# Will this change to a Trainium2 kernel pass its check?

The kernel runs 3 model parts in a row (beit, qwen317, starcoder3) on the 8 cores of one Trainium2 chip. It is written with Tile and Bass and kept as a source tree under src/, which a build step joins into one file. The check builds it, runs it in the instruction-level simulator with the race detector on, and compares the outputs with a reference. The source before the change passes.

## The change

~~~diff
--- a/src/beit/attention.py
+++ b/src/beit/attention.py
@@ -12,11 +12,11 @@
     nc.tensor.wait_ge(s.cp, 4)
     landed(k, nc.tensor, "bpos", "bo_w")
 def score(k, w, u, m, e):
-    nc, s, t, rows = k.nc, k.s, k.t, slice(64 * e, 64 * e + 64)
+    nc, s, t = k.nc, k.s, k.t
     nc.tensor.wait_ge(s.fw[w % 2], 2 * (w // 2))
     for a, b in ((0, 512), (512, 640)):
         bank = wide(k, w)[:, a:b]
-        nc.tensor.matmul(bank, t.bqkt[rows, 0, m * 128:m * 128 + 128], t.bqkt[rows, 1, a:b], start=True, stop=False)
+        nc.tensor.matmul(bank, t.bqkt[:, e, m * 128:m * 128 + 128], t.bqkt[:, 2, a:b], start=True, stop=False)
         nc.tensor.matmul(bank, t.flip[:], t.bpos[:, e, 512 - 128 * m + a:512 - 128 * m + b], start=False, stop=True).then_inc(s.pw, 1)
     peak(k, u, w, 640, probs(k, u))
 def probs(k, u):
@@ -68,7 +68,8 @@
             for e in range(2):
                 weigh(k, row + 2 + e, w + e, probs(k, row + 2 + e))
         last = first + 2 * live
-        warm(k, last, 5 if i < 0 else 2)
+        if i < 1:
+            warm(k, last, 2 - 3 * i)
         if behind:
             m = order[i - 1]
             project(k, last, m, n)
--- a/src/beit/mlp.py
+++ b/src/beit/mlp.py
@@ -30,9 +30,11 @@
     landed(k, nc.tensor, "bup_w")
     nc.tensor.wait_ge(s.fn[n % 4], n // 4)
     accumulate(k, narrow(k, n), lambda j: t.bhall[:, m * 128:m * 128 + 128, j], lambda j: t.bup_w[:, j, :], 8, t.brow[:]).then_inc(s.pn, 1)
+    return at._replace(n=n + 1)
+def activate(k, i, n):
+    nc, s = k.nc, k.s
     nc.scalar.wait_ge(s.pn, n + 1)
-    nc.scalar.activation(t.bhr[:, at.hid % 2, :], narrow(k, n), AF.Gelu_apprx_tanh).then_inc(s.fn[n % 4], 1)
-    return at._replace(n=n + 1, hid=at.hid + 1)
+    nc.scalar.activation(k.t.bhr[:, i % 2, :], narrow(k, n), AF.Gelu_apprx_tanh).then_inc(s.fn[n % 4], 1)
 def turn(k, at, i, made):
     n = at.n
     k.nc.tensor.wait_ge(k.s.fn[made % 4], made // 4 + 1)
--- a/src/beit/plan.py
+++ b/src/beit/plan.py
@@ -15,11 +15,13 @@
     *stack(arena.ACTS + 20_480, 1, 1, ("bpts", [128, 2, 640], BF), ("bmix", [128, 128], BF)),
     *stack(arena.ACTS + 24_576, 0, 3, ("bpart", [128, 5, 1024], BF)),
     *stack(arena.ACTS + 34_816, 0, 4, ("bxt", [128, 80, 8], F32), ("bhs", [128, 80, 8], BF)),
-    *stack(arena.ACTS + 38_656, 0, 1, ("bqkv", [128, 5, 384], BF), ("bqkt", [128, 2, 640], BF), ("bpos", [128, 2, 1152], BF), ("bp", [128, 2, 2, 640], BF)),
+    *stack(arena.ACTS + 38_656, 0, 1, ("bqkv", [128, 5, 384], BF), ("bqkt", [128, 3, 640], BF), ("bpos", [128, 2, 1152], BF), ("bp", [128, 2, 2, 640], BF)),
     *stack(arena.ACTS + 38_656, 2, 3, ("bhr", [128, 2, 512], BF), ("bhidt", [128, 2, 512], BF)),
-    *stack(arena.ACTS + 54_784, 0, 0, ("bxr", [80, 1024], BF), ("bbias", [1, 384], BF), ("bbiasf", [128, 384], F32)),
-    *stack(arena.ACTS + 54_784, 1, 6, ("nx", [128, 512], F32), ("nsq", [128, 512], F32)),
-    *stack(arena.ACTS + 59_392, 3, 4, ("by", [128, 80, 8], BF), ("brows", [80, 1024], BF)),
+    *stack(arena.ACTS + 56_064, 0, 0, ("bxr", [80, 1024], BF), ("bbias", [1, 384], BF)),
+    *stack(12_288, 0, 0, ("bbiasf", [128, 384], F32)),
+    *stack(arena.ACTS + 56_064, 1, 6, ("nx", [128, 512], F32), ("nsq", [128, 512], F32)),
+    *stack(16_384, 3, 4, ("by", [128, 80, 8], BF)),
+    *stack(arena.ACTS + 60_160, 3, 4, ("brows", [80, 1024], BF)),
 ]
 def loads(k, part):
     ins, t = k.ins, k.t
--- a/src/beit/qkv.py
+++ b/src/beit/qkv.py
@@ -22,7 +22,7 @@
             ln.scale(k, m, slot)
         elif kind == "W":
             done = sum(x[0] in "BTQF" for x in ORDER[:ORDER.index(g)])
-            warm(k, at.n + done, 3)
+            warm(k, at.n + done, 2)
         elif kind == "T":
             ln.turn(k, m, slot["T", m])
         elif kind == "B":
@@ -71,6 +71,8 @@
     nc.tensor.wait_ge(s.fn[made % 4], made // 4 + 1)
     flip(k, n, t.bqkv[:, m, :256], 2)
     nc.scalar.wait_ge(s.pn, n + 1)
-    nc.scalar.activation(t.bqkt[:, 0, m * 128:m * 128 + 128], narrow16(k, n)[:, :128], AF.Copy, scale=SCALE)
-    nc.scalar.copy(t.bqkt[:, 1, m * 128:m * 128 + 128], narrow16(k, n)[:, 128:256]).then_inc(s.fn[n % 4], 1)
+    for e in range(2):
+        rows = slice(64 * e, 64 * e + 64)
+        nc.scalar.activation(t.bqkt[rows, e, m * 128:m * 128 + 128], narrow16(k, n)[rows, :128], AF.Copy, scale=SCALE)
+    nc.scalar.copy(t.bqkt[:, 2, m * 128:m * 128 + 128], narrow16(k, n)[:, 128:256]).then_inc(s.fn[n % 4], 1)
 
--- a/src/common/consts.py
+++ b/src/common/consts.py
@@ -16,6 +16,8 @@
         nc.gpsimd.affine_select(
             out=m[:], in_=m[:], pattern=pattern, base=base, channel_multiplier=1, compare_op=op, fill=fill,
         ).then_inc(s.cp, 1)
+    for e in range(2):
+        nc.vector.memset(t.bqkt[64 - 64 * e:128 - 64 * e, e, :], 0.0)
     nc.vector.memset(t.zeros[:], 0.0).then_inc(s.cd, 1)
     nc.vector.memset(t.ones[:], 1.0).then_inc(s.cd, 1)
     nc.vector.memset(t.one[:], 1.0).then_inc(s.cd, 1)
--- a/src/qwen317/qkv.py
+++ b/src/qwen317/qkv.py
@@ -15,8 +15,8 @@
     return at._replace(w=w + 1)
 def rotate(k, at, m):
     nc, s, t = k.nc, k.s, k.t
-    qk, v, sw, ms, rd, ra = t.qn[:, m], t.qv[:, m], t.qsw[:, m], t.qms[:, m], 3 * m, 2 + 3 * m
-    nc.scalar.wait_ge(s.ra, 2)
+    qk, v, sw, ms, rd, ra = t.qn[:, m], t.qv[:, m], t.qsw[:, m], t.qms[:, m], 3 * m, 4 * m + 1
+    nc.scalar.wait_ge(s.ra, ra)
     for h in range(3):
         last = nc.scalar.activation(t.qjunk[:, m, h], qk[:, h], AF.Square, accum_out=ms[:, h:h + 1])
     last.then_inc(s.ra, 1)
@@ -24,7 +24,7 @@
     nc.scalar.activation(ms, ms, AF.Ln, bias=t.eps[:, 0:1], scale=1.0 / 128).then_inc(s.ra, 1)
     nc.scalar.wait_ge(s.ra, ra + 2)
     nc.scalar.activation(ms, ms, AF.Exp, scale=-0.5).then_inc(s.ra, 1)
-    nc.vector.wait_ge(s.ra, m + 1)
+    nc.vector.wait_ge(s.ra, ra)
     nc.vector.wait_ge(s.cd, 13)
     nc.vector.tensor_tensor(sw[:, :, :64], qk[:, :, 64:], t.qsg[:, m, :, :64], op=OP.mult)
     nc.vector.tensor_tensor(sw[:, :, 64:], qk[:, :, :64], t.qsg[:, m, :, 64:], op=OP.mult)
--- a/src/schedule.py
+++ b/src/schedule.py
@@ -79,13 +79,14 @@
     at = b_mlp.enter_sum(k, at, (2,), rest)
     warm(k, at.n, 3)
     at = b_mlp.enter_center(k, at, rest)
-    warm(k, at.n, 2)
     nc.tensor.wait_ge(s.vec2, b_qkv.VEC2)
-    made[3] = at.n + 1
+    made[3] = at.n
+    at = b_mlp.up(k, at, 3, 3)
     at = b_mlp.enter_finish(k, at, 4, rest)
-    at = b_mlp.up(k, at, 3, 3)
+    b_mlp.activate(k, 0, made[3])
     made[4] = at.n
     at = b_mlp.up(k, at, 4, 3)
+    b_mlp.activate(k, 1, made[4])
     for i, m in enumerate(last):
         n = at.n
         at = b_mlp.turn(k, at, i, made[m])
@@ -94,22 +95,22 @@
     for m in (0, 1):
         made[m] = at.n
         at = b_mlp.up(k, at, m, 4)
-    n = at.n
-    at = b_mlp.turn(k, at, 2, made[0])
-    at = b_mlp.down(k, at, 0, 2, n, 2)
+        b_mlp.activate(k, 2 + m, made[m])
     y = t.by[:, 48:, :]
     norm.table(k)
     at = b_mlp.leave(k, at, 5, last)
     at = norm.rms_sum(k, at, y)
+    n = at.n
+    at = b_mlp.turn(k, at, 2, made[0])
+    at = b_mlp.down(k, at, 0, 2, n, 2)
+    at = q_tok.arrive(k, at, 7, y)
     made[2] = at.n
     at = b_mlp.up(k, at, 2, 4)
-    n = at.n
-    at = b_mlp.turn(k, at, 3, made[1])
-    at = q_tok.arrive(k, at, 7, y)
-    at = b_mlp.down(k, at, 1, 3, n, 2)
-    n = at.n
-    at = b_mlp.turn(k, at, 4, made[2])
-    at = b_mlp.down(k, at, 2, 4, n, 2)
+    b_mlp.activate(k, 4, made[2])
+    for i, m in ((3, 1), (4, 2)):
+        n = at.n
+        at = b_mlp.turn(k, at, i, made[m])
+        at = b_mlp.down(k, at, m, i, n, 2)
     b_mlp.send(k, 6, rest, range(at.w - 3, at.w))
     exchange.grant(k, 1)
     warm(k, at.n, 8)
@@ -124,21 +125,18 @@
     norm.table(k)
     for m in range(2):
         at = q_qkv.product(k, at, m, 7)
-    for m in range(2):
         at = q_qkv.rotate(k, at, m)
     nc.gpsimd.wait_ge(s.credit[1], 16)
-    mixed = []
     for m in range(2):
         n = at.n
         at = q_qkv.turn(k, at, m)
         at = q_attn.score(k, at, m, n)
     for m in range(2):
         at = q_attn.mix(k, at, m, u + 2 * m)
-        mixed.append(at.n - 1)
-    for eng in (nc.scalar, nc.vector):
-        eng.wait_ge(s.sent[6], 16)
-    for m in range(2):
-        at = q_attn.project(k, at, m, mixed[m], 9 + m)
+        if m == 0:
+            for eng in (nc.scalar, nc.vector):
+                eng.wait_ge(s.sent[6], 16)
+        at = q_attn.project(k, at, m, at.n - 1, 9 + m)
     attention_done = (s.pw, 2 * at.w)
     at = q_tok.keep(k, at, y)
     at = b_mlp.leave(k, at, 6, (0, 1, 2))
~~~

## Review

The change moves tiles in plan.py, adds memsets in consts.py, splits activate from up and reorders schedule.py. How does src/schedule.py order the phases?

~~~text
$ cat -n src/schedule.py | sed -n '1,80p'
1	from types import SimpleNamespace
2	from src.beit import attention as b_attn, mlp as b_mlp, plan as beit, qkv as b_qkv, residual as b_res
3	from src.common import arena, consts, exchange, norm, sems, stream, vectors
4	from src.common.evac import by_act, by_dve
5	from src.common.rows import rows
6	from src.common.types import At, BF, F32
7	from src.common.warm import warm
8	from src.qwen317 import attention as q_attn, mlp as q_mlp, plan as qwen, qkv as q_qkv, tables, tokens as q_tok
9	from src.starcoder3 import mlp as s_mlp, plan as star, tokens as s_tok
10	def run(tc, ins, outs):
11	    nc = tc.nc
12	    base = -(-nc.sbuf_base // 32) * 32
13	    with nc.sbuf_tensor("arena", [128, arena.SBUF // 2], BF), nc.psum_tensor("psum", [128, 4096], F32) as psum:
14	        t = arena.place(nc, base, consts.ROWS + beit.ROWS + qwen.ROWS + star.ROWS)
15	        k = SimpleNamespace(tc=tc, nc=nc, ins=ins, outs=outs, s=sems.take(tc), t=t, psum=psum, load={}, dmas=0)
16	        k.y = [nc.dram_tensor(f"y{i}", list(outs[i].shape), BF) for i in range(2)]
17	        tensors = lambda names: [getattr(t, n)[:] for n in names] + [psum[:, :]]
18	        done = {(k.s.end[0], 3): tensors(n for n in vars(t) if n not in star.LATE)}
19	        done |= {(k.s.got[x], 16): [y[:, :]] for x, y in zip((8, 17), k.y)}
20	        with tc.tile_critical(name="first", done=done):
21	            at = section(k)
22	            finish(k, 0, (nc.tensor, nc.scalar, nc.vector))
23	        for out, y in zip(outs, k.y):
24	            nc.sync.dma_start(out[:, :], y[:, :])
25	        done = {(k.s.end[1], 4): tensors(n for n in star.USED if n[:4] != "sout")}
26	        done |= {(k.s.got[24 + i], 16): [getattr(t, f"sout{i}")[:]] for i in range(6)}
27	        with tc.tile_critical(name="last", done=done):
28	            star_mlp(k, at)
29	            finish(k, 1, (nc.tensor, nc.scalar, nc.vector, nc.gpsimd))
30	        for m in range(2):
31	            for i in range(3):
32	                nc.sync.dma_start(outs[2][128 * m:128 * m + 128, 1024 * i:1024 * i + 1024], getattr(t, f"sout{3 * m + i}")[:])
33	def finish(k, i, engines):
34	    for eng in engines:
35	        eng.drain().then_inc(k.s.end[i], 1)
36	def begin(k):
37	    nc, s, t = k.nc, k.s, k.t
38	    stream.issue(k, beit.loads(k, 0))
39	    vectors.load(k, nc.scalar, s.vec, t.bvec, [f"beit_{n}" for n in beit.VECTORS[:2]])
40	    for i, n in enumerate("qkv"):
41	        nc.scalar.dma_start(t.bbias[:, i * 128:i * 128 + 128], k.ins[f"beit_b_{n}"][:].unsqueeze(0)).then_inc(s.vec, 16)
42	    norm.table(k)
43	    consts.build(k)
44	    nc.tensor.wait_ge(s.cp, 2)
45	    nc.tensor.wait_ge(s.cd, 6)
46	    warm(k, 0, 20)
47	    vectors.load(k, nc.gpsimd, s.vec2, t.bvec[:, 16:], [f"beit_{n}" for n in beit.VECTORS[2:]])
48	    nc.gpsimd.dma_start(t.brow[:], k.ins["beit_b_up"][:].unsqueeze(0)).then_inc(s.vec2, 16)
49	    vectors.load(k, nc.gpsimd, s.vec2, t.qvec, qwen.VECTORS)
50	    qwen.small(k, nc.gpsimd)
51	    for row, n in ((t.srow, "up"), (t.sbias, "down")):
52	        nc.gpsimd.dma_start(row[:], k.ins[f"starcoder3_b_{n}"][:].unsqueeze(0)).then_inc(s.vec2, 16)
53	    k.pid = nc.sync.partition_id()
54	    stream.issue(k, beit.loads(k, 1))
55	    stream.issue(k, qwen.loads(k, 0))
56	    stream.issue(k, qwen.loads(k, 1, (s.got[7], 16)))
57	    stream.issue(k, qwen.loads(k, 2, (s.got[12], 16)))
58	def section(k):
59	    nc, s, t = k.nc, k.s, k.t
60	    begin(k)
61	    at, turned = b_qkv.run(k, At())
62	    b_qkv.vectors(k)
63	    at = b_res.start(k, at)
64	    nc.gpsimd.wait_ge(s.pn, at.n)
65	    exchange.grant(k, 0)
66	    nc.gpsimd.wait_ge(s.credit[0], 16)
67	    b_attn.ready(k, turned)
68	    at = b_attn.run(k, at, (3, 4, 0, 1, 2), {3: (0, (3,)), 4: (1, (4,)), 2: (2, (0, 1, 2))})
69	    return beit_mlp(k, at)
70	def beit_mlp(k, at):
71	    nc, s, t = k.nc, k.s, k.t
72	    last, rest, made = (3, 4), (0, 1, 2), {}
73	    at = b_mlp.enter_sum(k, at, (0, 1), last)
74	    warm(k, at.n, 2)
75	    at = b_mlp.enter_center(k, at, last)
76	    warm(k, at.n, 2)
77	    at = b_mlp.enter_finish(k, at, 3, last)
78	    tables.build(k)
79	    at = b_mlp.enter_sum(k, at, (2,), rest)
80	    warm(k, at.n, 3)
~~~

The lines showed a single critical section where begin, b_qkv.run, b_attn.run and beit_mlp follow each other, with loads issued on queues at lines 38 to 57. What do lines 80 to 155 of src/schedule.py run?

~~~text
$ cat -n src/schedule.py | sed -n '80,155p'
80	    warm(k, at.n, 3)
81	    at = b_mlp.enter_center(k, at, rest)
82	    warm(k, at.n, 2)
83	    nc.tensor.wait_ge(s.vec2, b_qkv.VEC2)
84	    made[3] = at.n + 1
85	    at = b_mlp.enter_finish(k, at, 4, rest)
86	    at = b_mlp.up(k, at, 3, 3)
87	    made[4] = at.n
88	    at = b_mlp.up(k, at, 4, 3)
89	    for i, m in enumerate(last):
90	        n = at.n
91	        at = b_mlp.turn(k, at, i, made[m])
92	        at = b_mlp.down(k, at, m, i, n, i)
93	    b_mlp.send(k, 5, last, (at.w - 2, at.w - 1))
94	    for m in (0, 1):
95	        made[m] = at.n
96	        at = b_mlp.up(k, at, m, 4)
97	    n = at.n
98	    at = b_mlp.turn(k, at, 2, made[0])
99	    at = b_mlp.down(k, at, 0, 2, n, 2)
100	    y = t.by[:, 48:, :]
101	    norm.table(k)
102	    at = b_mlp.leave(k, at, 5, last)
103	    at = norm.rms_sum(k, at, y)
104	    made[2] = at.n
105	    at = b_mlp.up(k, at, 2, 4)
106	    n = at.n
107	    at = b_mlp.turn(k, at, 3, made[1])
108	    at = q_tok.arrive(k, at, 7, y)
109	    at = b_mlp.down(k, at, 1, 3, n, 2)
110	    n = at.n
111	    at = b_mlp.turn(k, at, 4, made[2])
112	    at = b_mlp.down(k, at, 2, 4, n, 2)
113	    b_mlp.send(k, 6, rest, range(at.w - 3, at.w))
114	    exchange.grant(k, 1)
115	    warm(k, at.n, 8)
116	    return qwen_layer(k, at, y, (s.pw, 2 * at.w))
117	def publish(k, x, y, out, ends):
118	    for n in ends:
119	        k.nc.gpsimd.wait_ge(k.s.fn[n % 4], n // 4 + 1)
120	    exchange.gather_rows(k, x, y[:, :].rearrange("(m r p) f -> m r p f", p=16, r=8), out)
121	def qwen_layer(k, at, y, beit_done):
122	    nc, s, t = k.nc, k.s, k.t
123	    u = at.soft
124	    norm.table(k)
125	    for m in range(2):
126	        at = q_qkv.product(k, at, m, 7)
127	    for m in range(2):
128	        at = q_qkv.rotate(k, at, m)
129	    nc.gpsimd.wait_ge(s.credit[1], 16)
130	    mixed = []
131	    for m in range(2):
132	        n = at.n
133	        at = q_qkv.turn(k, at, m)
134	        at = q_attn.score(k, at, m, n)
135	    for m in range(2):
136	        at = q_attn.mix(k, at, m, u + 2 * m)
137	        mixed.append(at.n - 1)
138	    for eng in (nc.scalar, nc.vector):
139	        eng.wait_ge(s.sent[6], 16)
140	    for m in range(2):
141	        at = q_attn.project(k, at, m, mixed[m], 9 + m)
142	    attention_done = (s.pw, 2 * at.w)
143	    at = q_tok.keep(k, at, y)
144	    at = b_mlp.leave(k, at, 6, (0, 1, 2))
145	    by_done = (s.nd, at.dve)
146	    for m in range(2):
147	        warm(k, at.n, 3)
148	        at = q_tok.enter_sum(k, at, m, 9 + m)
149	        warm(k, at.n, 2)
150	        at = q_tok.enter_finish(k, at, m, 11 + m, 7)
151	    at = rows(k, at, t.by[:], t.brows[:], by_done, (by_act, by_act))
152	    y0_ends = (at.n - 2, at.n - 1)
153	    warm(k, at.n, 4)
154	    nc.gpsimd.wait_ge(s.got[12], 16)
155	    publish(k, 8, k.y[0], t.brows[:], y0_ends)
~~~

The first lines of the schedule do not show where the moved tiles lie. Which tiles, offsets and phase numbers does src/beit/plan.py list, and which loads fill them?

~~~text
$ cat -n src/beit/plan.py | sed -n '1,70p'
1	from concourse import bass
2	from src.common import arena
3	from src.common.arena import stack
4	from src.common.stream import by_features, by_rows
5	from src.common.types import BF, F32
6	VECTORS = ("g_a", "b_a", "b_o", "ls_a", "g_m", "b_m", "b_down", "ls_m")
7	ROWS = [
8	    *stack(1_920, 0, 9, ("bvec", [128, 64], BF), ("bvecf", [128, 64], F32), ("lsbo", [128, 8], F32), ("lsbd", [128, 8], F32),
9	           ("mx", [128, 4], F32), ("rs", [128, 4], F32), ("nsum", [128, 48], F32), ("nrstd", [128, 48], F32),
10	           ("bst", [128, 2, 2, 6], F32), ("bmv", [128, 5, 2], F32), ("brs", [128, 5], F32), ("brow", [1, 512], BF)),
11	    *stack(arena.BEIT_W, 0, 3, ("bqkv_w", [128, 3, 8, 128], BF), ("bo_w", [128, 1024], BF), ("bup_w", [128, 8, 512], BF), ("bdown_w", [128, 4, 1024], BF)),
12	    *stack(arena.ACTS, 0, 0, ("bx", [128, 5, 1024], BF), ("bh0", [128, 8, 640], BF), ("bxn", [128, 2, 1024], BF)),
13	    *stack(arena.ACTS, 1, 4, ("bgot", [128, 5, 1024], BF)),
14	    *stack(arena.ACTS + 10_240, 1, 3, ("bhall", [128, 640, 8], BF)),
15	    *stack(arena.ACTS + 20_480, 1, 1, ("bpts", [128, 2, 640], BF), ("bmix", [128, 128], BF)),
16	    *stack(arena.ACTS + 24_576, 0, 3, ("bpart", [128, 5, 1024], BF)),
17	    *stack(arena.ACTS + 34_816, 0, 4, ("bxt", [128, 80, 8], F32), ("bhs", [128, 80, 8], BF)),
18	    *stack(arena.ACTS + 38_656, 0, 1, ("bqkv", [128, 5, 384], BF), ("bqkt", [128, 2, 640], BF), ("bpos", [128, 2, 1152], BF), ("bp", [128, 2, 2, 640], BF)),
19	    *stack(arena.ACTS + 38_656, 2, 3, ("bhr", [128, 2, 512], BF), ("bhidt", [128, 2, 512], BF)),
20	    *stack(arena.ACTS + 54_784, 0, 0, ("bxr", [80, 1024], BF), ("bbias", [1, 384], BF), ("bbiasf", [128, 384], F32)),
21	    *stack(arena.ACTS + 54_784, 1, 6, ("nx", [128, 512], F32), ("nsq", [128, 512], F32)),
22	    *stack(arena.ACTS + 59_392, 3, 4, ("by", [128, 80, 8], BF), ("brows", [80, 1024], BF)),
23	]
24	def loads(k, part):
25	    ins, t = k.ins, k.t
26	    x = lambda m: (f"bx{m}", [(t.bx[:, m, :], ins["beit_x"][m * 128:m * 128 + 128, :])], None)
27	    if part == 0:
28	        yield x(0)
29	        yield x(1)
30	        for i, n in enumerate("qkv"):
31	            yield f"bw{n}", [(t.bqkv_w[:, i], ins[f"beit_w_{n}"].rearrange("(p j) n -> p j n", j=8))], None
32	        for m in range(2, 5):
33	            yield x(m)
34	        return
35	    yield "bxr", [(t.bxr[16 * m:16 * m + 16, :], ins["beit_x"][bass.ds(k.pid * 16 + m * 128, 16), :]) for m in range(5)], None
36	    rows = [ins["beit_pos_bias"][e:e + 1, 0:1152] for e in range(2)]
37	    yield "bpos", [(t.bpos[:, e, :], bass.AP(row.tensor, row.offset, [[1, 128], [1, 1152]])) for e, row in enumerate(rows)], None
38	    yield "bo_w", [(t.bo_w[:], ins["beit_w_o"][:, :])], None
39	    yield "bup_w", by_features(t.bup_w, ins["beit_w_up"], 0), None
40	    yield "bdown_w", by_rows(t.bdown_w, ins["beit_w_down"], 1024), None
41	def vec(k, name, f32=True):
42	    i = VECTORS.index(name)
43	    return (k.t.bvecf if f32 else k.t.bvec)[:, 8 * i:8 * i + 8]
~~~

The placement function is arena.place, whose module arena is imported in src/schedule.py line 3. How does src/common/arena.py compute offsets, what do the two phase numbers of stack mean, and what does it check?

~~~text
$ cat -n src/common/arena.py | sed -n '1,70p'
1	from types import SimpleNamespace
2	from src.common.types import BF, F32
3	SBUF = 212_640
4	FIXED, BEIT_W, ACTS, QWEN_W = 0, 18_432, 43_008, 113_664
5	def stack(offset, born, dies, *items):
6	    rows = []
7	    for name, shape, dtype in items:
8	        size = 4 if dtype is F32 else 2
9	        for d in shape[1:]:
10	            size *= d
11	        rows.append((name, shape, dtype, offset, -(-size // 32) * 32, born, dies))
12	        offset += -(-size // 32) * 32
13	    return rows
14	def check(rows):
15	    for i, (name, _, _, at, size, born, dies) in enumerate(rows):
16	        assert at + size <= SBUF, (name, at + size)
17	        for other, _, _, at2, size2, born2, dies2 in rows[:i]:
18	            assert name != other and (at + size <= at2 or at2 + size2 <= at or dies < born2 or dies2 < born), (name, other)
19	def place(nc, base, rows):
20	    check(rows)
21	    return SimpleNamespace(**{name: nc.alloc_sbuf_tensor_at(name, shape, dtype, offset=base + at) for name, shape, dtype, at, *_ in rows})
22	def wide(k, w):
23	    return k.psum[:, w % 2 * 1024:w % 2 * 1024 + 1024]
24	def narrow(k, n):
25	    b = 4 + n % 4
26	    return k.psum[:, b * 512:b * 512 + 512]
27	def narrow16(k, n):
28	    return narrow(k, n).bitcast(BF)
~~~

The arena check compares names, byte ranges and phase numbers, and the end of each tile with SBUF; it looks at nothing of the run. New ends from plan.py: bp ends at ACTS + 38,656 + 3,840 + 3,840 + 4,608 + 5,120 = ACTS + 56,064; by sits at 16,384 and bbiasf at 12,288. Hazards: sharing at 12,288 and 16,384, unwritten or unordered bqkt zeros, psum ring reuse after split activate, ra counts. What tiles does src/common/consts.py place, and in what order do its engines signal?

~~~text
$ cat -n src/common/consts.py | sed -n '1,60p'
1	from src.common.arena import stack
2	from src.common.types import AX, BF, F32, OP
3	ROWS = stack(
4	    0, 0, 9, ("ident", [128, 128], BF), ("flip", [128, 128], BF), ("mask", [128, 128], BF), ("sel", [128, 16], BF),
5	    ("ones", [128, 128], F32), ("one", [1, 128], BF), ("eps", [128, 2], F32),
6	) + stack(13_824, 0, 9, ("zeros", [128, 512], BF))
7	def build(k):
8	    nc, s, t = k.nc, k.s, k.t
9	    for i, (m, value, pattern, base, op, fill) in enumerate((
10	        (t.ident, 1.0, [[-1, 128]], 0, OP.is_equal, 0.0),
11	        (t.flip, 1.0, [[1, 128]], -127, OP.is_equal, 0.0),
12	        (t.mask, 0.0, [[-1, 128]], 0, OP.is_ge, -1e30),
13	    )):
14	        nc.gpsimd.memset(m[:], value).then_inc(s.cp, 1)
15	        nc.gpsimd.wait_ge(s.cp, 2 * i + 1)
16	        nc.gpsimd.affine_select(
17	            out=m[:], in_=m[:], pattern=pattern, base=base, channel_multiplier=1, compare_op=op, fill=fill,
18	        ).then_inc(s.cp, 1)
19	    nc.vector.memset(t.zeros[:], 0.0).then_inc(s.cd, 1)
20	    nc.vector.memset(t.ones[:], 1.0).then_inc(s.cd, 1)
21	    nc.vector.memset(t.one[:], 1.0).then_inc(s.cd, 1)
22	    nc.vector.memset(t.eps[:, 0:1], 1e-6).then_inc(s.cd, 1)
23	    nc.vector.memset(t.eps[:, 1:2], 1e-5).then_inc(s.cd, 1)
24	    nc.vector.wait_ge(s.cp, 2)
25	    with nc.allow_low_precision("each sum is of one 1 and seven 0"):
26	        nc.vector.tensor_reduce(t.sel[:], t.ident[:].rearrange("k (r p) -> k p r", p=16), axis=AX.X, op=OP.add).then_inc(s.cd, 1)
~~~

The arena lines show that overlap is legal when one tile dies before the other is born, so other plans decide the sharing. Which stack rows do all files of src place, and at what offsets and phases?

~~~text
$ grep -rnE 'stack\(|^ +\(?\("|\], (BF|F32)\)' src
src/starcoder3/plan.py:7:    *stack(14_848, 0, 9, ("srow", [1, 768], BF)),
src/starcoder3/plan.py:8:    *stack(6_144, 0, 9, ("sbias", [1, 3072], BF)),
src/starcoder3/plan.py:9:    *stack(arena.BEIT_W, 5, 7, ("sup0_w", [128, 16, 768], BF)),
src/starcoder3/plan.py:10:    *stack(Q, 5, 7, ("sup1_w", [128, 8, 768], BF), ("sdown0_w", [128, 2, 3072], BF)),
src/starcoder3/plan.py:11:    *stack(Q + 24_576, 6, 7, ("shall", [128, 256, 24], BF), ("sdown1_w", [128, 4, 3072], BF), ("sgot", [128, 2, 3072], BF)),
src/starcoder3/plan.py:12:    *stack(A + 33_280, 6, 7, ("sx", [128, 32, 24], F32), ("shs", [128, 32, 24], BF), ("shr", [128, 2, 768], BF)),
src/starcoder3/plan.py:13:    *stack(A, 7, 7, ("spart", [128, 2, 3072], BF), ("shidt", [128, 2, 768], BF)),
src/starcoder3/plan.py:14:    *stack(A + 18_432, 7, 7, ("srows", [16, 6, 1024], BF)),
src/starcoder3/plan.py:15:    *stack(A + 42_752, 7, 7, *((f"sout{i}", [128, 1024], BF) for i in range(6))),
src/qwen317/plan.py:9:    *stack(4_096, 0, 9, ("qvec", [128, 80], BF), ("qvecf", [128, 80], F32), ("qms", [128, 2, 3], F32), ("qy", [128, 32, 16], BF)),
src/qwen317/plan.py:10:    *stack(A + 62_720, 5, 9, ("qrows", [32, 2048], BF)),
src/qwen317/plan.py:11:    *stack(arena.QWEN_W, 0, 4, ("qqkv_w", [128, 16, 512], BF), ("qo_w", [128, 2, 2048], BF)),
src/qwen317/plan.py:12:    *stack(arena.QWEN_W + 24_576, 0, 5, ("qgu_w", [128, 2, 16, 768], BF), ("qdown_w", [128, 6, 2048], BF)),
src/qwen317/plan.py:13:    *stack(A + 62_720, 0, 4, ("qcg", [128, 2, 3, 128], F32), ("qsg", [128, 2, 3, 128], F32), ("qcs", [128, 2, 2, 64], BF), ("qg", [128, 2, 128], BF)),
src/qwen317/plan.py:14:    *stack(A + 42_752, 3, 5, ("qhall", [128, 256, 16], BF)),
src/qwen317/plan.py:15:    *stack(A + 10_240, 4, 5, ("qgot", [128, 2, 2048], BF), ("qx", [128, 32, 16], F32)),
src/qwen317/plan.py:16:    *stack(A + 24_576, 4, 5, ("qpart", [128, 2, 2048], BF)),
src/qwen317/plan.py:17:    *stack(A + 50_944, 3, 5, ("qhs", [128, 32, 16], BF)),
src/qwen317/plan.py:18:    *stack(arena.BEIT_W, 4, 4, ("qn", [128, 2, 3, 128], F32), ("qsw", [128, 2, 3, 128], F32), ("qrot", [128, 2, 384], BF), ("qjunk", [128, 2, 3, 128], BF), ("qv", [128, 2, 3, 128], F32), ("qkt", [128, 3, 256], BF),
src/qwen317/plan.py:19:           ("qval", [128, 2, 128], BF), ("qp", [128, 4, 256], BF), ("qpts", [128, 2, 512], BF), ("qmix", [128, 2, 256], BF)),
src/qwen317/plan.py:20:    *stack(A, 5, 5, ("qact", [128, 2, 768], F32), ("qhr", [128, 2, 768], BF)),
src/qwen317/plan.py:21:    *stack(A + 20_480, 5, 5, ("qhidt", [128, 2, 768], BF)),
src/schedule.py:13:    with nc.sbuf_tensor("arena", [128, arena.SBUF // 2], BF), nc.psum_tensor("psum", [128, 4096], F32) as psum:
src/common/arena.py:5:def stack(offset, born, dies, *items):
src/common/consts.py:3:ROWS = stack(
src/common/consts.py:4:    0, 0, 9, ("ident", [128, 128], BF), ("flip", [128, 128], BF), ("mask", [128, 128], BF), ("sel", [128, 16], BF),
src/common/consts.py:5:    ("ones", [128, 128], F32), ("one", [1, 128], BF), ("eps", [128, 2], F32),
src/common/consts.py:6:) + stack(13_824, 0, 9, ("zeros", [128, 512], BF))
src/beit/plan.py:8:    *stack(1_920, 0, 9, ("bvec", [128, 64], BF), ("bvecf", [128, 64], F32), ("lsbo", [128, 8], F32), ("lsbd", [128, 8], F32),
src/beit/plan.py:9:           ("mx", [128, 4], F32), ("rs", [128, 4], F32), ("nsum", [128, 48], F32), ("nrstd", [128, 48], F32),
src/beit/plan.py:10:           ("bst", [128, 2, 2, 6], F32), ("bmv", [128, 5, 2], F32), ("brs", [128, 5], F32), ("brow", [1, 512], BF)),
src/beit/plan.py:11:    *stack(arena.BEIT_W, 0, 3, ("bqkv_w", [128, 3, 8, 128], BF), ("bo_w", [128, 1024], BF), ("bup_w", [128, 8, 512], BF), ("bdown_w", [128, 4, 1024], BF)),
src/beit/plan.py:12:    *stack(arena.ACTS, 0, 0, ("bx", [128, 5, 1024], BF), ("bh0", [128, 8, 640], BF), ("bxn", [128, 2, 1024], BF)),
src/beit/plan.py:13:    *stack(arena.ACTS, 1, 4, ("bgot", [128, 5, 1024], BF)),
src/beit/plan.py:14:    *stack(arena.ACTS + 10_240, 1, 3, ("bhall", [128, 640, 8], BF)),
src/beit/plan.py:15:    *stack(arena.ACTS + 20_480, 1, 1, ("bpts", [128, 2, 640], BF), ("bmix", [128, 128], BF)),
src/beit/plan.py:16:    *stack(arena.ACTS + 24_576, 0, 3, ("bpart", [128, 5, 1024], BF)),
src/beit/plan.py:17:    *stack(arena.ACTS + 34_816, 0, 4, ("bxt", [128, 80, 8], F32), ("bhs", [128, 80, 8], BF)),
src/beit/plan.py:18:    *stack(arena.ACTS + 38_656, 0, 1, ("bqkv", [128, 5, 384], BF), ("bqkt", [128, 2, 640], BF), ("bpos", [128, 2, 1152], BF), ("bp", [128, 2, 2, 640], BF)),
src/beit/plan.py:19:    *stack(arena.ACTS + 38_656, 2, 3, ("bhr", [128, 2, 512], BF), ("bhidt", [128, 2, 512], BF)),
(43 lines in all)
~~~

The plan lines put bbias and bbiasf in phase 0 beside bqkt. How does src/beit/qkv.py write and read bbiasf, bqkt and bqkv, and in what order is each product issued?

~~~text
$ cat -n src/beit/qkv.py | sed -n '1,80p'
1	from src.beit import ln
2	from src.beit.plan import vec
3	from src.beit.config import SCALE
4	from src.common.arena import narrow, narrow16
5	from src.common.matmul import accumulate, flip
6	from src.common.stream import landed
7	from src.common.types import AF, OP
8	from src.common.warm import warm
9	VEC, VEC2 = 16 * 5, 16 * 17
10	ORDER = "S0 S1 X0 T0 X1 T1 B0 S2 X2 W0 Q0 T2 S3 X3 W1 Q1 F0 T3 S4 X4 W2 Q2 F1 T4 W3 Q3 F2 W4 Q4 F3 F4".split()
11	def run(k, at):
12	    nc, s, t = k.nc, k.s, k.t
13	    groups = [g for g in ORDER if g[0] in "BTQF"]
14	    slot = {(g[0], int(g[1])): at.n + i for i, g in enumerate(groups)}
15	    nc.vector.wait_ge(s.vec, VEC)
16	    nc.vector.tensor_copy(t.bvecf[:, :16], t.bvec[:, :16]).then_inc(s.cd, 1)
17	    for g in ORDER:
18	        kind, m = g[0], int(g[1])
19	        if kind == "S":
20	            ln.stats(k, m)
21	        elif kind == "X":
22	            ln.scale(k, m, slot)
23	        elif kind == "W":
24	            done = sum(x[0] in "BTQF" for x in ORDER[:ORDER.index(g)])
25	            warm(k, at.n + done, 3)
26	        elif kind == "T":
27	            ln.turn(k, m, slot["T", m])
28	        elif kind == "B":
29	            fold_norm(k, slot["B", 0])
30	        elif kind == "Q":
31	            product(k, m, slot["Q", m], slot["T", m], slot["B", 0])
32	        else:
33	            turn_heads(k, m, slot["F", m], slot["Q", m])
34	    return at._replace(n=at.n + len(groups)), [slot["F", m] for m in range(5)]
35	def vectors(k):
36	    nc, s, t = k.nc, k.s, k.t
37	    nc.vector.wait_ge(s.vec2, VEC2)
38	    nc.vector.tensor_copy(t.bvecf[:, 16:], t.bvec[:, 16:]).then_inc(s.cd, 1)
39	    nc.vector.wait_ge(s.cd, 10)
40	    nc.vector.tensor_tensor(t.lsbo[:], vec(k, "ls_a"), vec(k, "b_o"), op=OP.mult).then_inc(s.cd, 1)
41	    nc.vector.tensor_tensor(t.lsbd[:], vec(k, "ls_m"), vec(k, "b_down"), op=OP.mult).then_inc(s.cd, 1)
42	def fold_norm(k, n):
43	    nc, s, t = k.nc, k.s, k.t
44	    nc.tensor.wait_ge(s.vec, VEC)
45	    landed(k, nc.tensor, "bwq", "bwk", "bwv")
46	    nc.tensor.wait_ge(s.fn[n % 4], n // 4)
47	    bias = vec(k, "b_a", f32=False)
48	    bank = narrow(k, n)[:, :384]
49	    accumulate(k, bank, lambda j: bias[:, j:j + 1].to_broadcast([128, 128]), lambda j: t.bqkv_w[:, :, j, :], 8, t.bbias[:]).then_inc(s.pn, 1)
50	    nc.vector.wait_ge(s.pn, n + 1)
51	    nc.vector.tensor_copy(t.bbiasf[:], bank).then_inc(s.fn[n % 4], 1)
52	    for eng, half in ((nc.vector, range(5)), (nc.scalar, range(5, 8))):
53	        eng.wait_ge(s.pn, n + 1)
54	        eng.wait_ge(s.cd, 7)
55	        for j in half:
56	            w, g = t.bqkv_w[:, :, j, :], vec(k, "g_a")[:, j:j + 1]
57	            last = nc.vector.tensor_scalar(w, w, g, None, op0=OP.mult) if eng is nc.vector else nc.scalar.activation(w, w, AF.Copy, scale=g)
58	        last.then_inc(s.cd, 1)
59	def product(k, m, n, turned, bias):
60	    nc, s, t = k.nc, k.s, k.t
61	    nc.tensor.wait_ge(s.fn[n % 4], n // 4)
62	    nc.tensor.wait_ge(s.fn[turned % 4], turned // 4 + 1)
63	    nc.tensor.wait_ge(s.cd, 9)
64	    bank = narrow(k, n)[:, :384]
65	    accumulate(k, bank, lambda j: t.bh0[:, j, m * 128:m * 128 + 128], lambda j: t.bqkv_w[:, :, j, :], 8).then_inc(s.pn, 1)
66	    nc.vector.wait_ge(s.pn, n + 1)
67	    nc.vector.wait_ge(s.fn[bias % 4], bias // 4 + 1)
68	    nc.vector.tensor_tensor(t.bqkv[:, m, :], bank, t.bbiasf[:], op=OP.add).then_inc(s.fn[n % 4], 1)
69	def turn_heads(k, m, n, made):
70	    nc, s, t = k.nc, k.s, k.t
71	    nc.tensor.wait_ge(s.fn[made % 4], made // 4 + 1)
72	    flip(k, n, t.bqkv[:, m, :256], 2)
73	    nc.scalar.wait_ge(s.pn, n + 1)
74	    nc.scalar.activation(t.bqkt[:, 0, m * 128:m * 128 + 128], narrow16(k, n)[:, :128], AF.Copy, scale=SCALE)
75	    nc.scalar.copy(t.bqkt[:, 1, m * 128:m * 128 + 128], narrow16(k, n)[:, 128:256]).then_inc(s.fn[n % 4], 1)
~~~

The diff makes score read three planes of bqkt. Which waits stand before those reads in src/beit/attention.py?

~~~text
$ cat -n src/beit/attention.py | sed -n '1,80p'
1	from src.common import exchange
2	from src.common.arena import narrow, narrow16, wide
3	from src.common.evac import by_act, by_dve
4	from src.common.matmul import flip
5	from src.common.softmax import peak, weigh
6	from src.common.stream import landed
7	from src.common.warm import warm
8	def ready(k, turned):
9	    nc, s = k.nc, k.s
10	    for n in turned:
11	        nc.tensor.wait_ge(s.fn[n % 4], n // 4 + 1)
12	    nc.tensor.wait_ge(s.cp, 4)
13	    landed(k, nc.tensor, "bpos", "bo_w")
14	def score(k, w, u, m, e):
15	    nc, s, t, rows = k.nc, k.s, k.t, slice(64 * e, 64 * e + 64)
16	    nc.tensor.wait_ge(s.fw[w % 2], 2 * (w // 2))
17	    for a, b in ((0, 512), (512, 640)):
18	        bank = wide(k, w)[:, a:b]
19	        nc.tensor.matmul(bank, t.bqkt[rows, 0, m * 128:m * 128 + 128], t.bqkt[rows, 1, a:b], start=True, stop=False)
20	        nc.tensor.matmul(bank, t.flip[:], t.bpos[:, e, 512 - 128 * m + a:512 - 128 * m + b], start=False, stop=True).then_inc(s.pw, 1)
21	    peak(k, u, w, 640, probs(k, u))
22	def probs(k, u):
23	    return k.t.bp[:, u // 2 % 2, u % 2, :]
24	def turn(k, n, u, e):
25	    k.nc.tensor.wait_ge(k.s.sp, u + 1)
26	    flip(k, n, probs(k, u), 5)
27	    (by_act if e else by_dve)(k, k.t.bpts[:, e, :], narrow16(k, n)[:, :640], (k.s.pn, n + 1), k.s.fn[n % 4])
28	def mix(k, n, n0):
29	    nc, s, t = k.nc, k.s, k.t
30	    nc.tensor.wait_ge(s.fn[n % 4], n // 4)
31	    bank = narrow(k, n)[:, :128]
32	    for e in range(2):
33	        rows = slice(64 * e, 64 * e + 64)
34	        nc.tensor.wait_ge(s.fn[(n0 + e) % 4], (n0 + e) // 4 + 1)
35	        for r in range(5):
36	            last = nc.tensor.matmul(bank[rows, :], t.bqkv[:, r, 256 + 64 * e:320 + 64 * e], t.bpts[:, e, r * 128:r * 128 + 128], start=r == 0, stop=r == 4)
37	    last.then_inc(s.pn, 1)
38	    by_act(k, t.bmix[:], bank, (s.pn, n + 1), s.fn[n % 4])
39	def project(k, n, m, mixed):
40	    nc, s, t = k.nc, k.s, k.t
41	    for i in range(2):
42	        q = n + i
43	        nc.tensor.wait_ge(s.fn[q % 4], q // 4)
44	        nc.tensor.wait_ge(s.fn[mixed % 4], mixed // 4 + 1)
45	        nc.tensor.matmul(narrow(k, q), t.bmix[:], t.bo_w[:, i * 512:i * 512 + 512], start=True, stop=True).then_inc(s.pn, 1)
46	        by_act(k, t.bpart[:, m, i * 512:i * 512 + 512], narrow(k, q), (s.pn, q + 1), s.fn[q % 4])
47	def send(k, x, tiles, ends):
48	    nc, s, t = k.nc, k.s, k.t
49	    for n in ends:
50	        nc.gpsimd.wait_ge(s.fn[n % 4], n // 4 + 1)
51	    a, b = tiles[0], tiles[-1] + 1
52	    exchange.scatter(k, x, t.bgot[:, a:b, :], t.bpart[:, a:b, :])
53	def run(k, at, order, sends):
54	    u, ends, turned = at.soft, {}, None
55	    warm(k, at.n, 9)
56	    for i in range(-1, len(order) + 1):
57	        n, w, row = at.n, at.w, u + 2 * i
58	        live, ahead, behind = 0 <= i < len(order), i + 1 < len(order), turned is not None
59	        first = n + behind
60	        for e in range(2):
61	            if ahead:
62	                score(k, w + e, row + 2 + e, order[i + 1], e)
63	            if behind and e == 0:
64	                mix(k, n, turned)
65	            if live:
66	                turn(k, first + e, row + e, e)
67	        if ahead:
68	            for e in range(2):
69	                weigh(k, row + 2 + e, w + e, probs(k, row + 2 + e))
70	        last = first + 2 * live
71	        warm(k, last, 5 if i < 0 else 2)
72	        if behind:
73	            m = order[i - 1]
74	            project(k, last, m, n)
75	            ends[m] = (last, last + 1)
76	            if m in sends:
77	                x, tiles = sends[m]
78	                send(k, x, tiles, [q for j in tiles for q in ends[j]])
79	        turned, at = first if live else None, at._replace(n=last + 2 * behind, w=w + 2 * ahead)
80	    return at._replace(soft=u + 2 * len(order))
~~~

The diff splits the activation out of up and drops the hid counter. How do up, turn, down, leave and the enter functions in src/beit/mlp.py use n, fn, pn and hid?

~~~text
$ cat -n src/beit/mlp.py | sed -n '1,80p'
1	from src.beit import residual
2	from src.beit.plan import vec
3	from src.common import exchange, norm
4	from src.common.arena import narrow, narrow16, wide
5	from src.common.evac import by_act, by_dve
6	from src.common.matmul import accumulate, flip, fold
7	from src.common.stream import landed
8	from src.common.types import AF
9	def own(k, tiles):
10	    return slice(16 * tiles[0], 16 * tiles[-1] + 16)
11	def enter_sum(k, at, x_in, tiles):
12	    nc, t, n, o = k.nc, k.t, at.n, own(k, tiles)
13	    for x in x_in:
14	        nc.tensor.wait_ge(k.s.got[x], 16)
15	    sums = fold(k, n, [t.bgot[:, m, :] for m in tiles], 8)
16	    at = residual.add(k, at._replace(n=n + 1), n, sums, "ls_a", o.start, o.stop, t.bxt[:, o, :])
17	    return norm.ln_sum(k, at, t.bxt[:, o, :])
18	def enter_center(k, at, tiles):
19	    return norm.ln_center(k, at, k.t.bxt[:, own(k, tiles), :], 1024)
20	def enter_finish(k, at, x, tiles):
21	    nc, s, t, o = k.nc, k.s, k.t, own(k, tiles)
22	    at = norm.ln_finish(k, at, vec(k, "g_m"), vec(k, "b_m"), 1024, 0, t.bhs[:, o, :])
23	    nc.gpsimd.wait_ge(s.nd, at.dve)
24	    exchange.gather(k, x, t.bhall[:, 8 * o.start:8 * o.stop, :].rearrange("p (m r t) c -> p m r (t c)", r=8, t=16),
25	                    t.bhs[:, o, :].rearrange("p (m t) c -> p m (t c)", t=16))
26	    return residual.add_bias(k, at, o.start, o.stop)
27	def up(k, at, m, x):
28	    nc, s, t, n = k.nc, k.s, k.t, at.n
29	    nc.tensor.wait_ge(s.got[x], 16)
30	    landed(k, nc.tensor, "bup_w")
31	    nc.tensor.wait_ge(s.fn[n % 4], n // 4)
32	    accumulate(k, narrow(k, n), lambda j: t.bhall[:, m * 128:m * 128 + 128, j], lambda j: t.bup_w[:, j, :], 8, t.brow[:]).then_inc(s.pn, 1)
33	    nc.scalar.wait_ge(s.pn, n + 1)
34	    nc.scalar.activation(t.bhr[:, at.hid % 2, :], narrow(k, n), AF.Gelu_apprx_tanh).then_inc(s.fn[n % 4], 1)
35	    return at._replace(n=n + 1, hid=at.hid + 1)
36	def turn(k, at, i, made):
37	    n = at.n
38	    k.nc.tensor.wait_ge(k.s.fn[made % 4], made // 4 + 1)
39	    flip(k, n, k.t.bhr[:, i % 2, :], 4)
40	    by_dve(k, k.t.bhidt[:, i % 2, :], narrow16(k, n)[:, :512], (k.s.pn, n + 1), k.s.fn[n % 4])
41	    return at._replace(n=n + 1)
42	def down(k, at, m, i, turned, sent):
43	    nc, s, t, w = k.nc, k.s, k.t, at.w
44	    landed(k, nc.tensor, "bdown_w")
45	    nc.tensor.wait_ge(s.fn[turned % 4], turned // 4 + 1)
46	    nc.tensor.wait_ge(s.fw[w % 2], 2 * (w // 2))
47	    for h in range(2):
48	        cols = slice(h * 512, h * 512 + 512)
49	        accumulate(k, wide(k, w)[:, cols], lambda c: t.bhidt[:, i % 2, c * 128:c * 128 + 128], lambda c: t.bdown_w[:, c, cols], 4).then_inc(s.pw, 1)
50	        (nc.scalar if h else nc.vector).wait_ge(s.sent[sent], 16)
51	        (by_act if h else by_dve)(k, t.bpart[:, m, cols], wide(k, w)[:, cols], (s.pw, 2 * w + 1 + h), s.fw[w % 2])
52	    return at._replace(w=w + 1)
53	def send(k, x, tiles, ends):
54	    nc, s, t = k.nc, k.s, k.t
55	    for w in ends:
56	        nc.gpsimd.wait_ge(s.fw[w % 2], 2 * (w // 2) + 2)
57	    a, b = tiles[0], tiles[-1] + 1
58	    exchange.scatter(k, x, t.bgot[:, a:b, :], t.bpart[:, a:b, :])
59	def leave(k, at, x_in, tiles):
60	    t, n, o = k.t, at.n, own(k, tiles)
61	    k.nc.tensor.wait_ge(k.s.got[x_in], 16)
62	    sums = fold(k, n, [t.bgot[:, m, :] for m in tiles], 8)
63	    return residual.add(k, at._replace(n=n + 1), n, sums, "ls_m", o.start, o.stop, t.by[:, o, :])
~~~

The printed rows give beit at 1,920 and sbias at 6,144 in the fixed area, so bbiasf 12,288 + 1,536 = 13,824 meets zeros, zeros and srow end at 16,384, and by ends at 17,664, under 18,432. hid is dropped and the parities remain. Which engines increment ra in product and rotate of src/qwen317/qkv.py?

~~~text
$ cat -n src/qwen317/qkv.py | sed -n '1,80p'
1	from src.common.arena import narrow16, wide
2	from src.common.evac import by_act
3	from src.common.matmul import accumulate, flip
4	from src.common.stream import landed
5	from src.common.types import AF, OP
6	def product(k, at, m, x):
7	    nc, s, t, w = k.nc, k.s, k.t, at.w
8	    nc.tensor.wait_ge(s.got[x], 16)
9	    landed(k, nc.tensor, "qwq", "qwk", "qwv")
10	    nc.tensor.wait_ge(s.fw[w % 2], 2 * (w // 2))
11	    accumulate(k, wide(k, w)[:, :512], lambda j: t.qhall[:, m * 128:m * 128 + 128, j], lambda j: t.qqkv_w[:, j, :], 16).then_inc(s.pw, 2)
12	    nc.scalar.wait_ge(s.pw, 2 * w + 2)
13	    nc.scalar.copy(t.qn[:, m].rearrange("t h d -> t (h d)"), wide(k, w)[:, :384]).then_inc(s.ra, 1)
14	    nc.scalar.copy(t.qval[:, m, :], wide(k, w)[:, 384:512]).then_inc(s.fw[w % 2], 2)
15	    return at._replace(w=w + 1)
16	def rotate(k, at, m):
17	    nc, s, t = k.nc, k.s, k.t
18	    qk, v, sw, ms, rd, ra = t.qn[:, m], t.qv[:, m], t.qsw[:, m], t.qms[:, m], 3 * m, 2 + 3 * m
19	    nc.scalar.wait_ge(s.ra, 2)
20	    for h in range(3):
21	        last = nc.scalar.activation(t.qjunk[:, m, h], qk[:, h], AF.Square, accum_out=ms[:, h:h + 1])
22	    last.then_inc(s.ra, 1)
23	    nc.scalar.wait_ge(s.ra, ra + 1)
24	    nc.scalar.activation(ms, ms, AF.Ln, bias=t.eps[:, 0:1], scale=1.0 / 128).then_inc(s.ra, 1)
25	    nc.scalar.wait_ge(s.ra, ra + 2)
26	    nc.scalar.activation(ms, ms, AF.Exp, scale=-0.5).then_inc(s.ra, 1)
27	    nc.vector.wait_ge(s.ra, m + 1)
28	    nc.vector.wait_ge(s.cd, 13)
29	    nc.vector.tensor_tensor(sw[:, :, :64], qk[:, :, 64:], t.qsg[:, m, :, :64], op=OP.mult)
30	    nc.vector.tensor_tensor(sw[:, :, 64:], qk[:, :, :64], t.qsg[:, m, :, 64:], op=OP.mult)
31	    nc.vector.tensor_tensor(v, qk, t.qcg[:, m], op=OP.mult).then_inc(s.rd, 1)
32	    nc.vector.wait_ge(s.rd, rd + 1)
33	    nc.vector.tensor_tensor(v, v, sw, op=OP.add).then_inc(s.rd, 1)
34	    nc.vector.wait_ge(s.rd, rd + 2)
35	    nc.vector.wait_ge(s.ra, ra + 3)
36	    nc.vector.tensor_tensor(t.qrot[:, m, :].rearrange("t (h d) -> t h d", h=3), v, ms.unsqueeze(2).to_broadcast([128, 3, 128]), op=OP.mult).then_inc(s.rd, 1)
37	    return at
38	def turn(k, at, m):
39	    n = at.n
40	    k.nc.tensor.wait_ge(k.s.rd, 3 * m + 3)
41	    flip(k, n, k.t.qrot[:, m, :], 3)
42	    by_act(k, k.t.qkt[:, :, m * 128:m * 128 + 128], narrow16(k, n)[:, :384].rearrange("p (h q) -> p h q", h=3), (k.s.pn, n + 1), k.s.fn[n % 4])
43	    return at._replace(n=n + 1)
~~~

The lines above show that all printed increments of ra sit on the scalar engine: one in product and three in rotate, so 4m + 1 fits in either order of vector and scalar. The mlp lines hand the sums over to norm, whose counters at.n and at.dve cross the split activation. How many banks does each function of src/common/norm.py take, and on which semaphores does it wait?

~~~text
$ cat -n src/common/norm.py | sed -n '1,80p'
1	from src.common.arena import narrow
2	from src.common.types import AF, AX, OP
3	from src.common.vectors import long, wide
4	def table(k):
5	    k.nc.scalar.preload_act_table_set("natural_log_exp_and_others")
6	def block(tile, t, c):
7	    return tile[:, :t * c].rearrange("p (t c) -> p t c", c=c)
8	def across(k, n, step, t):
9	    nc, s = k.nc, k.s
10	    nc.tensor.wait_ge(s.fn[n % 4], n // 4)
11	    nc.tensor.wait_ge(s.nd, step)
12	    nc.tensor.matmul(narrow(k, n)[:, :t], k.t.ones[:], k.t.nsum[:, :t], start=True, stop=True).then_inc(s.pn, 1)
13	def rstd(k, at, n, t, d, eps):
14	    nc, s = k.nc, k.s
15	    r = k.t.nrstd[:, :t]
16	    nc.scalar.wait_ge(s.pn, n + 1)
17	    nc.scalar.activation(r, narrow(k, n)[:, :t], AF.Ln, bias=k.t.eps[:, eps:eps + 1], scale=1.0 / d).then_inc(s.fn[n % 4], 1)
18	    nc.scalar.wait_ge(s.fn[n % 4], n // 4 + 1)
19	    nc.scalar.activation(r, r, AF.Exp, scale=-0.5).then_inc(s.na, 1)
20	def ln_sum(k, at, x):
21	    nc, s = k.nc, k.s
22	    nc.vector.wait_ge(s.nd, at.dve)
23	    nc.vector.tensor_reduce(k.t.nsum[:, :x.shape[1]], x, axis=AX.X, op=OP.add).then_inc(s.nd, 1)
24	    return at._replace(dve=at.dve + 1)
25	def ln_center(k, at, x, d):
26	    nc, s, n, q = k.nc, k.s, at.n, at.dve
27	    _, t, c = x.shape
28	    cent, sq = block(k.t.nx, t, c), block(k.t.nsq, t, c)
29	    across(k, n, q, t)
30	    nc.vector.wait_ge(s.pn, n + 1)
31	    nc.vector.scalar_tensor_tensor(cent, wide(narrow(k, n)[:, :t], c), -1.0 / d, x, op0=OP.mult, op1=OP.add).then_inc(s.fn[n % 4], 1)
32	    nc.vector.wait_ge(s.fn[n % 4], n // 4 + 1)
33	    nc.vector.tensor_tensor(sq, cent, cent, op=OP.mult).then_inc(s.nd, 1)
34	    nc.vector.wait_ge(s.nd, q + 1)
35	    nc.vector.tensor_reduce(k.t.nsum[:, :t], sq, axis=AX.X, op=OP.add).then_inc(s.nd, 1)
36	    return at._replace(n=n + 1, dve=q + 2)
37	def ln_finish(k, at, g, b, d, eps, out):
38	    nc, s, n, q = k.nc, k.s, at.n, at.dve
39	    _, t, c = out.shape
40	    cent, sq = block(k.t.nx, t, c), block(k.t.nsq, t, c)
41	    across(k, n, q, t)
42	    nc.vector.wait_ge(s.nd, q)
43	    nc.vector.tensor_tensor(sq, cent, long(g, t), op=OP.mult).then_inc(s.nd, 1)
44	    rstd(k, at, n, t, d, eps)
45	    nc.vector.wait_ge(s.na, at.norm + 1)
46	    nc.vector.wait_ge(s.nd, q + 1)
47	    nc.vector.tensor_tensor(sq, sq, wide(k.t.nrstd[:, :t], c), op=OP.mult).then_inc(s.nd, 1)
48	    nc.vector.wait_ge(s.nd, q + 2)
49	    nc.vector.tensor_tensor(out, sq, long(b, t), op=OP.add).then_inc(s.nd, 1)
50	    return at._replace(n=n + 1, norm=at.norm + 1, dve=q + 3)
51	def rms_sum(k, at, x):
52	    nc, s, q = k.nc, k.s, at.dve
53	    _, t, c = x.shape
54	    sq = block(k.t.nsq, t, c)
55	    nc.vector.wait_ge(s.nd, q)
56	    nc.vector.tensor_tensor(sq, x, x, op=OP.mult).then_inc(s.nd, 1)
57	    nc.vector.wait_ge(s.nd, q + 1)
58	    nc.vector.tensor_reduce(k.t.nsum[:, :t], sq, axis=AX.X, op=OP.add).then_inc(s.nd, 1)
59	    return at._replace(dve=q + 2)
60	def rms_finish(k, at, x, g, d, eps, out):
61	    nc, s, n, q = k.nc, k.s, at.n, at.dve
62	    _, t, c = x.shape
63	    many = out.shape[2] // c
64	    xg = block(k.t.nx, t, many * c)
65	    across(k, n, q, t)
66	    twice = x if many == 1 else x.unsqueeze(2).to_broadcast([128, t, many, c])
67	    split = (lambda v: v) if many == 1 else (lambda v: v.rearrange("p t (m c) -> p t m c", m=many))
68	    nc.vector.tensor_tensor(split(xg), twice, split(long(g, t)), op=OP.mult).then_inc(s.nd, 1)
69	    rstd(k, at, n, t, d, eps)
70	    nc.vector.wait_ge(s.na, at.norm + 1)
71	    nc.vector.wait_ge(s.nd, q + 1)
72	    nc.vector.tensor_tensor(out, xg, wide(k.t.nrstd[:, :t], many * c), op=OP.mult).then_inc(s.nd, 1)
73	    return at._replace(n=n + 1, norm=at.norm + 1, dve=q + 2)
~~~

The base A in the qwen rows decides whether qhall and qcg meet the moved tiles. What are A and the loads of src/qwen317/plan.py?

~~~text
$ cat -n src/qwen317/plan.py | sed -n '1,60p'
1	from src.common import arena
2	from src.common.arena import stack
3	from src.common.stream import by_features, by_rows
4	from src.common.types import BF, F32
5	VECTORS = ("qwen317_g_a", "qwen317_g_m", "starcoder3_g_m", "starcoder3_b_m")
6	STARTS = (0, 16, 32, 56, 80)
7	A = arena.ACTS
8	ROWS = [
9	    *stack(4_096, 0, 9, ("qvec", [128, 80], BF), ("qvecf", [128, 80], F32), ("qms", [128, 2, 3], F32), ("qy", [128, 32, 16], BF)),
10	    *stack(A + 62_720, 5, 9, ("qrows", [32, 2048], BF)),
11	    *stack(arena.QWEN_W, 0, 4, ("qqkv_w", [128, 16, 512], BF), ("qo_w", [128, 2, 2048], BF)),
12	    *stack(arena.QWEN_W + 24_576, 0, 5, ("qgu_w", [128, 2, 16, 768], BF), ("qdown_w", [128, 6, 2048], BF)),
13	    *stack(A + 62_720, 0, 4, ("qcg", [128, 2, 3, 128], F32), ("qsg", [128, 2, 3, 128], F32), ("qcs", [128, 2, 2, 64], BF), ("qg", [128, 2, 128], BF)),
14	    *stack(A + 42_752, 3, 5, ("qhall", [128, 256, 16], BF)),
15	    *stack(A + 10_240, 4, 5, ("qgot", [128, 2, 2048], BF), ("qx", [128, 32, 16], F32)),
16	    *stack(A + 24_576, 4, 5, ("qpart", [128, 2, 2048], BF)),
17	    *stack(A + 50_944, 3, 5, ("qhs", [128, 32, 16], BF)),
18	    *stack(arena.BEIT_W, 4, 4, ("qn", [128, 2, 3, 128], F32), ("qsw", [128, 2, 3, 128], F32), ("qrot", [128, 2, 384], BF), ("qjunk", [128, 2, 3, 128], BF), ("qv", [128, 2, 3, 128], F32), ("qkt", [128, 3, 256], BF),
19	           ("qval", [128, 2, 128], BF), ("qp", [128, 4, 256], BF), ("qpts", [128, 2, 512], BF), ("qmix", [128, 2, 256], BF)),
20	    *stack(A, 5, 5, ("qact", [128, 2, 768], F32), ("qhr", [128, 2, 768], BF)),
21	    *stack(A + 20_480, 5, 5, ("qhidt", [128, 2, 768], BF)),
22	]
23	def loads(k, part, gate=None):
24	    ins, t = k.ins, k.t
25	    if part == 0:
26	        for n, a, b in (("q", 0, 256), ("k", 256, 384), ("v", 384, 512)):
27	            w = ins[f"qwen317_w_{n}"].rearrange("(h p j) n -> h p j n", p=128, j=8)
28	            yield f"qw{n}", [(t.qqkv_w[:, 8 * h:8 * h + 8, a:b], w[h]) for h in range(2)], gate
29	        yield "qo_w", by_rows(t.qo_w, ins["qwen317_w_o"], 1024), gate
30	    if part < 2:
31	        n = ("gate", "up")[part]
32	        yield f"qw{n}", [d for h in range(2) for d in by_features(t.qgu_w[:, part, 8 * h:8 * h + 8, :], ins[f"qwen317_w_{n}"], h)], gate
33	    else:
34	        yield "qdown", by_rows(t.qdown_w, ins["qwen317_w_down"], 1024), gate
35	def small(k, eng):
36	    ins, t, sem = k.ins, k.t, k.s.vec2
37	    for i, n in enumerate(("cos", "sin")):
38	        eng.dma_start(t.qcs[:, i], ins[f"qwen317_{n}"].rearrange("(m t) d -> t m d", t=128)).then_inc(sem, 16)
39	    for i, n in enumerate(("g_qn", "g_kn")):
40	        eng.dma_start(t.qg[:, i], ins[f"qwen317_{n}"][:].unsqueeze(0).to_broadcast([128, 128])).then_inc(sem, 16)
41	def vec(k, name):
42	    i = VECTORS.index(name)
43	    return k.t.qvecf[:, STARTS[i]:STARTS[i + 1]]
~~~

The qwen rows use A = ACTS, so qhs ends at A + 51,968 and qcg starts at A + 62,720, clear of nsq and brows; across takes a single bank. Open remains the memset of bqkt without its own increment. Lines 74 and 75 of src/beit/qkv.py already publish two writes with one increment, as the new loop does. Does the check agree that the remaining hazards are closed?

## Verdict

1. Memory: bqkt grows, and bp ends at 38,656+3,840+3,840+4,608+5,120 = 56,064 past ACTS, where bxr and nx start. nsq ends at 60,160, where brows starts; brows ends at 62,208, below qcg at 62,720. bbiasf fills 12,288 to 13,824, between sbias and zeros; by starts at 16,384, the end of srow. qhall still covers attention tiles; gather 7 follows got[5] from the cores.
2. Scores: each plane 0/1 holds one head and zeros in the other 64 partitions, plane 2 holds the keys, so sums are unchanged. The memsets precede six cd increments on vector, awaited at schedule.py 45. That a later increment covers them is likely, as qkv.py 74-75 relies on it.
3. Split Gelu: up(3) takes bank n, finish n+1, and activate runs before that bank returns. Indices 0,1,2,3,4 match turn. up(2) stands after turn 2, so bhr[0] has been read. No cycle: got[3] needs the earlier gather.
4. ra: the printed increments are all on scalar, four per tile: waits 4m+1 to 4m+4 fit both tiles.
5. The greatest risk, step 2's memset completion, likely comes out safe.

Forecast: passes.

## The check

~~~text
tile_stack_beit_qwen317_starcoder3.py: 32 modules, 1225 lines
Relative error of output 0 in the simulator: 3.371e-03
Relative error of output 1 in the simulator: 4.708e-03
Relative error of output 2 in the simulator: 5.293e-03
1 passed
~~~

## What the pass rests on

The check passed, with relative errors of 3.371e-03, 4.708e-03 and 5.293e-03, so it agrees, while the cause stays unshown. The full-height score reads of bqkt rest on the two memsets in src/common/consts.py. Does the check fail once these are taken away?

The new score matmul contracts over all 128 partitions of bqkt[:, e, :], yet turn_heads writes only the 64 partitions of head e in plane e. The two memsets in consts.build fill the other half with zeros, which cancels the keys of the other head. Without them, the first score matmul on the tensor engine reads 64 partitions of a plane that nothing has written, so the run should stop on an uninitialized read of bqkt.

~~~diff
--- a/src/common/consts.py
+++ b/src/common/consts.py
@@ -16,8 +16,6 @@
         nc.gpsimd.affine_select(
             out=m[:], in_=m[:], pattern=pattern, base=base, channel_multiplier=1, compare_op=op, fill=fill,
         ).then_inc(s.cp, 1)
-    for e in range(2):
-        nc.vector.memset(t.bqkt[64 - 64 * e:128 - 64 * e, e, :], 0.0)
     nc.vector.memset(t.zeros[:], 0.0).then_inc(s.cd, 1)
     nc.vector.memset(t.ones[:], 1.0).then_inc(s.cd, 1)
     nc.vector.memset(t.one[:], 1.0).then_inc(s.cd, 1)
~~~

A bad read is likely: the simulator should report uninitialized bytes of bqkt read by the score matmul in src/beit/attention.py line 19, on the tensor engine, with no deadlock and no race before it.

~~~text
tile_stack_beit_qwen317_starcoder3.py: 32 modules, 1223 lines
E   concourse.bass_interp.WorkerFailure: Worker process crashed during simulation: 1 (exit code 1), 2 (exit code 1), 3 (exit code 1), 4 (exit code 1), 5 (exit code 1), 6 (exit code 1), 7 (exit code 1), 8 (exit code 1)
E   Worker 1 raised RuntimeError: Attempt to read data for sbuf tensor timed_kernel/bqkt_129 (id: 42) accessed memory that's partially uninitialized [len(self.mem_ids) = 104]
E   caused by RuntimeError: in instruction I-753: OpDebugInfo(OpDebugInfoData { op_name: None, tensorizer_id: None, filename: Some("tile_stack_beit_qwen317_starcoder3.py"), lineno: Some(198), bass_funcname: Some("beit_attention__score"), kernel_name: Some("test_tile_stack_beit_qwen317_starcoder3:timed_kernel"), 
E   (The other workers' errors are in this exception's `raised`, and on stderr.)
1 failed
~~~

## Why

In the changed kernel, score in src/beit/attention.py reads all 128 partitions of bqkt[:, e, :], while turn_heads in src/beit/qkv.py writes the 64 partitions of head e in that plane. Two vector memsets in src/common/consts.py write zeros to the other 64, so the other head's keys in plane 2 add nothing. The changed kernel passed; with both memsets removed, all 8 workers crashed, and worker 1 reported partially uninitialized memory of bqkt in score. This isolates the need for those bytes to be written, but not the zero value, the order of memset and matmul, the moved tiles, the ra counts or the split Gelu. In the two versions that passed, the bqkt partitions that score read had been written; in the one that failed, half the partitions of planes 0 and 1 had not.

Read before the verdict: src/schedule.py:1-80, src/schedule.py:80-155, src/beit/plan.py:1-70, src/common/arena.py:1-70, src/common/consts.py:1-60, src/beit/qkv.py:1-80, src/beit/attention.py:1-80, src/beit/mlp.py:1-80, src/qwen317/qkv.py:1-80, src/common/norm.py:1-80, src/qwen317/plan.py:1-60.
